# Will this change to a Trainium2 kernel pass its check?

The kernel runs 3 model parts in a row (beit, qwen317, starcoder3) on the 8 cores of one Trainium2 chip. It is written with Tile and Bass and kept as a source tree under src/, which a build step joins into one file. The check builds it, runs it in the instruction-level simulator with the race detector on, and compares the outputs with a reference. The source before the change passes.

## The change

~~~diff
--- a/src/schedule.py
+++ b/src/schedule.py
@@ -24,8 +24,8 @@
             begin(k)
             at = beit_front(k)
             at, turned = beit_handover(k, at)
-            at, attention_done, y0 = qwen_attention(k, at, turned)
-            at, y1 = qwen_mlp(k, at, attention_done, y0)
+            at, attention_done = qwen_attention(k, at, turned)
+            at, y1 = qwen_mlp(k, at, attention_done)
             star_mlp(k, at, y1)
             finish(k)
         with tc.If(nc.sync.partition_id() == 0):
@@ -163,17 +163,13 @@
     at = q_tok.enter_sum(k, at, 1, 11)
     warm(k, at.n, 2)
     at = q_tok.enter_finish(k, at, 1, 14)
-    at = b_mlp.leave(k, at, (12,), (0, 1, 2))
-    at = rows(k, at, t.by[:], t.brows[:], (s.nd, at.dve), (by_act, by_act))
-    return at, done, (at.n - 2, at.n - 1)
-def qwen_mlp(k, at, attention_done, y0):
+    return at, done
+def qwen_mlp(k, at, attention_done):
     nc, s, t = k.nc, k.s, k.t
     nc.sync.wait_ge(*attention_done)
     stream.issue(k, qwen.loads(k, 4, (s.got[14], 16)))
     stream.issue(k, star.loads(k, 0, ()))
     stream.issue(k, star.loads(k, 1, ()))
-    nc.gpsimd.wait_ge(s.got[14], 16)
-    publish(k, 19, k.y[0], t.brows[:], y0)
     ups = []
     for m in range(2):
         w = at.w
@@ -182,6 +178,10 @@
                 q_mlp.block(k, w + i, w, m, i, h, 13 + m)
         at = at._replace(w=w + 2)
         ups.append(w + 1)
+        if m == 0:
+            at = b_mlp.leave(k, at, (12,), (0, 1, 2))
+            at = rows(k, at, t.by[:], t.brows[:], (s.nd, at.dve), (by_act, by_dve))
+            publish(k, 19, k.y[0], t.brows[:], (at.n - 2, at.n - 1))
     for part in (2, 3):
         stream.issue(k, star.loads(k, part, ((s.pw, 2 * at.w), (s.got[18], 16))))
     nc.gpsimd.wait_ge(s.sent[12], 16)
~~~

## Review

The change moves b_mlp.leave, rows and publish 19 from before the MLP loop into its first pass. What do lines 1 to 80 of src/schedule.py show about the kernel's phases and imports?

~~~text
$ cat -n src/schedule.py | sed -n '1,80p'
1	from types import SimpleNamespace
2	from src.beit import attention as b_attn, mlp as b_mlp, plan as beit, qkv as b_qkv, residual as b_res
3	from src.common import arena, consts, exchange, norm, sems, stream, vectors
4	from src.common.evac import by_act, by_dve
5	from src.common.gains import merge, scale
6	from src.common.rows import rows
7	from src.common.stream import landed
8	from src.common.types import At, BF, F32
9	from src.common.warm import warm
10	from src.qwen317 import attention as q_attn, mlp as q_mlp, plan as qwen, qkv as q_qkv, tables, tokens as q_tok
11	from src.starcoder3 import mlp as s_mlp, plan as star, tokens as s_tok
12	def run(tc, ins, outs):
13	    nc = tc.nc
14	    base = -(-nc.sbuf_base // 32) * 32
15	    with nc.sbuf_tensor("arena", [128, arena.SBUF // 2], BF), nc.psum_tensor("psum", [128, 4096], F32) as psum:
16	        t = arena.place(nc, base, consts.ROWS + beit.ROWS + qwen.ROWS + star.ROWS)
17	        k = SimpleNamespace(tc=tc, nc=nc, ins=ins, outs=outs, s=sems.take(tc), t=t, psum=psum, load={}, dmas=0)
18	        k.y = [nc.dram_tensor(f"y{i}", list(outs[i].shape), BF) for i in range(2)]
19	        done = {(k.s.end, 4): [v[:] for n, v in vars(t).items() if n[:4] != "sout" and n not in star.UNDER_OUT] + [psum[:, :]]}
20	        done |= {(k.s.got[21], 16): [getattr(t, n)[:] for n in star.UNDER_OUT]}
21	        done |= {(k.s.got[19 + i], 16): [k.y[i][:, :]] for i in range(2)}
22	        done |= {(k.s.got[27 + i], 16): [getattr(t, f"sout{i}")[:]] for i in range(6)}
23	        with tc.tile_critical(name="layers", done=done):
24	            begin(k)
25	            at = beit_front(k)
26	            at, turned = beit_handover(k, at)
27	            at, attention_done, y0 = qwen_attention(k, at, turned)
28	            at, y1 = qwen_mlp(k, at, attention_done, y0)
29	            star_mlp(k, at, y1)
30	            finish(k)
31	        with tc.If(nc.sync.partition_id() == 0):
32	            for i in range(2):
33	                nc.sync.dma_start(outs[i][:, :], k.y[i][:, :])
34	            for m in range(2):
35	                for i in range(3):
36	                    nc.sync.dma_start(outs[2][128 * m:128 * m + 128, 1024 * i:1024 * i + 1024], getattr(t, f"sout{3 * m + i}")[:])
37	def finish(k):
38	    nc, s = k.nc, k.s
39	    for x in range(33):
40	        if x not in (7, 9):
41	            nc.gpsimd.wait_ge(s.sent[x], 16)
42	    for c in range(2):
43	        nc.gpsimd.wait_ge(s.credit_sent[c], 16)
44	    for eng in (nc.tensor, nc.scalar, nc.vector, nc.gpsimd):
45	        eng.drain().then_inc(s.end, 1)
46	def begin(k):
47	    nc, s, t = k.nc, k.s, k.t
48	    stream.issue(k, beit.loads(k, 0))
49	    vectors.load(k, nc.scalar, s.vec, t.bvec, [f"beit_{n}" for n in beit.VECTORS[:2]])
50	    for i, n in enumerate("qkv"):
51	        nc.scalar.dma_start(t.bbias[:, i * 128:i * 128 + 128], k.ins[f"beit_b_{n}"][:].unsqueeze(0)).then_inc(s.vec, 16)
52	    norm.table(k)
53	    consts.build(k)
54	    nc.tensor.wait_ge(s.cp, 2)
55	    nc.tensor.wait_ge(s.cd, 6)
56	    warm(k, 0, 20)
57	    vectors.load(k, nc.gpsimd, s.vec2, t.bvec[:, 16:], [f"beit_{n}" for n in beit.VECTORS[2:]])
58	    nc.gpsimd.dma_start(t.brow[:], k.ins["beit_b_up"][:].unsqueeze(0)).then_inc(s.vec2, 16)
59	    vectors.load(k, nc.gpsimd, s.vec2, t.qvec, qwen.VECTORS)
60	    qwen.small(k, nc.gpsimd)
61	    nc.gpsimd.dma_start(t.srow[:], k.ins["starcoder3_b_up"][:].unsqueeze(0)).then_inc(s.vec2, 16)
62	    k.pid = nc.sync.partition_id()
63	    stream.issue(k, beit.loads(k, 1))
64	    stream.issue(k, qwen.loads(k, 0))
65	    stream.issue(k, beit.mlp_loads(k))
66	    for part in (1, 2, 3):
67	        stream.issue(k, qwen.loads(k, part), 2)
68	def beit_front(k):
69	    nc, s, t = k.nc, k.s, k.t
70	    at, turned = b_qkv.run(k, At())
71	    b_qkv.vectors(k)
72	    tables.vectors(k)
73	    at = b_res.start(k, at)
74	    nc.gpsimd.wait_ge(s.pn, at.n)
75	    exchange.grant(k, 0)
76	    nc.gpsimd.wait_ge(s.credit[0], 16)
77	    b_attn.ready(k, turned)
78	    return b_attn.run(k, at, (3, 4, 0, 1, 2), {3: (0, (3,)), 4: (1, (4,)), 2: (2, (0, 1, 2))}, {})
79	def beit_handover(k, at):
80	    nc, s, t = k.nc, k.s, k.t
~~~

Lines 1 to 80 showed one critical section named layers, with manual semaphores, and finish waiting on sent semaphores. What do lines 79 to 158 of src/schedule.py show of the order of the phases around qwen_attention?

~~~text
$ cat -n src/schedule.py | sed -n '79,158p'
79	def beit_handover(k, at):
80	    nc, s, t = k.nc, k.s, k.t
81	    last, rest, made, w, g = (3, 4), (0, 1, 2), [], t.qqkv_w, qwen.vec(k, "qwen317_g_a")
82	    for eng in (nc.scalar, nc.vector):
83	        eng.wait_ge(s.cd, 13)
84	        landed(k, eng, "qwq", "qwk", "qwv")
85	    scale(k, w, g, 8)
86	    at = b_mlp.enter_sum(k, at, (0, 1), last)
87	    warm(k, at.n, 2)
88	    at = b_mlp.enter_center(k, at, last)
89	    warm(k, at.n, 2)
90	    at = b_mlp.enter_finish(k, at, 3, last)
91	    merge(k, w, 8, range(3))
92	    warm(k, at.n, 3)
93	    at = b_mlp.enter_sum(k, at, (2,), rest)
94	    warm(k, at.n, 3)
95	    nc.tensor.wait_ge(s.vec2, b_qkv.VEC2)
96	    at = b_mlp.enter_center(k, at, rest)
97	    warm(k, at.n, 2)
98	    made.append(at.n)
99	    at = b_mlp.up(k, at, 3, 3)
100	    at = b_mlp.enter_finish(k, at, 4, rest)
101	    b_mlp.activate(k, 0, made[0])
102	    made.append(at.n)
103	    at = b_mlp.up(k, at, 4, 3)
104	    b_mlp.activate(k, 1, made[1])
105	    for i, m in enumerate(last):
106	        at = mlp_down(k, at, m, i, made[i], i)
107	        b_mlp.send(k, 5 + i, (m,), (at.w - 1,))
108	    merge(k, w, 8, range(3, 8))
109	    tables.build(k)
110	    y = t.by[:, 48:, :]
111	    norm.table(k)
112	    warm(k, at.n, 4)
113	    at = b_mlp.leave(k, at, (5, 6), last)
114	    at = norm.rms_sum(k, at, y)
115	    warm(k, at.n, 4)
116	    at = q_tok.arrive(k, at, 8, y)
117	    for m in (0, 1):
118	        made.append(at.n)
119	        at = b_mlp.up(k, at, m, 4)
120	        b_mlp.activate(k, 2 + m, made[2 + m])
121	    at = mlp_down(k, at, 0, 2, made[2], 2)
122	    norm.table(k)
123	    n = at.n
124	    return b_mlp.turn(k, at, 3, made[3]), n
125	def mlp_down(k, at, m, i, made, sent):
126	    n = at.n
127	    at = b_mlp.turn(k, at, i, made)
128	    return b_mlp.down(k, at, m, i, n, sent)
129	def qwen_attention(k, at, turned):
130	    nc, s, t = k.nc, k.s, k.t
131	    u, before = at.soft, at.n - 1
132	    at = q_qkv.product(k, at, 0, 8)
133	    at = q_qkv.rotate(k, at, 0)
134	    at = b_mlp.down(k, at, 1, 3, turned, 2)
135	    warm(k, at.n, 4)
136	    for m in range(2):
137	        n = at.n
138	        if m == 1:
139	            at = q_qkv.product(k, at, 1, 8)
140	            at = q_qkv.rotate(k, at, 1)
141	            warm(k, at.n, 8)
142	            n = at.n
143	        at = q_qkv.turn(k, at, m)
144	        warm(k, at.n, 3)
145	        at = q_attn.score(k, at, m, n)
146	        warm(k, at.n, 6)
147	        at = q_attn.mix(k, at, m, u + 2 * m)
148	        warm(k, at.n, 2)
149	        if m == 0:
150	            for eng in (nc.scalar, nc.vector):
151	                for x in (5, 6):
152	                    eng.wait_ge(s.sent[x], 16)
153	        at = q_attn.project(k, at, m, at.n - 1, 10 + m)
154	    done, n = (s.pw, 2 * at.w), at.n
155	    at = b_mlp.up(k, at, 2, 4)
156	    at = q_tok.enter_sum(k, at, 0, 10)
157	    warm(k, at.n, 2)
158	    at = q_tok.enter_finish(k, at, 0, 13)
~~~

The earlier lines showed the phase order in run and the manual semaphores in finish. What do lines 159 to 238 of src/schedule.py show of the code that the change moves and of what follows it?

~~~text
$ cat -n src/schedule.py | sed -n '159,238p'
159	    b_mlp.activate(k, 4, n, before)
160	    at = mlp_down(k, at, 2, 4, n, 2)
161	    b_mlp.send(k, 12, (0, 1, 2), [at.w - 1])
162	    norm.table(k)
163	    at = q_tok.enter_sum(k, at, 1, 11)
164	    warm(k, at.n, 2)
165	    at = q_tok.enter_finish(k, at, 1, 14)
166	    at = b_mlp.leave(k, at, (12,), (0, 1, 2))
167	    at = rows(k, at, t.by[:], t.brows[:], (s.nd, at.dve), (by_act, by_act))
168	    return at, done, (at.n - 2, at.n - 1)
169	def qwen_mlp(k, at, attention_done, y0):
170	    nc, s, t = k.nc, k.s, k.t
171	    nc.sync.wait_ge(*attention_done)
172	    stream.issue(k, qwen.loads(k, 4, (s.got[14], 16)))
173	    stream.issue(k, star.loads(k, 0, ()))
174	    stream.issue(k, star.loads(k, 1, ()))
175	    nc.gpsimd.wait_ge(s.got[14], 16)
176	    publish(k, 19, k.y[0], t.brows[:], y0)
177	    ups = []
178	    for m in range(2):
179	        w = at.w
180	        for i in range(2):
181	            for h in range(2):
182	                q_mlp.block(k, w + i, w, m, i, h, 13 + m)
183	        at = at._replace(w=w + 2)
184	        ups.append(w + 1)
185	    for part in (2, 3):
186	        stream.issue(k, star.loads(k, part, ((s.pw, 2 * at.w), (s.got[18], 16))))
187	    nc.gpsimd.wait_ge(s.sent[12], 16)
188	    for m in range(2):
189	        at = q_mlp.down(k, at, m, ups[m], 10 + m)
190	        q_attn.send(k, 15 + m, m, (at.w - 2, at.w - 1))
191	    nc.gpsimd.wait_ge(s.pw, 2 * at.w)
192	    exchange.grant(k, 1)
193	    norm.table(k)
194	    for m in range(2):
195	        warm(k, at.n, 5)
196	        n = at.n
197	        at = s_tok.arrive_sum(k, q_tok.leave(k, at, m, 15 + m), m, n)
198	        warm(k, at.n, 3)
199	        at = s_tok.arrive_center(k, at, m)
200	        warm(k, at.n, 3)
201	        at = s_tok.arrive_finish(k, at, m, 17 + m)
202	    at = rows(k, at, t.qy[:], t.qrows[:32, :2048], (s.fn[n % 4], n // 4 + 1), (by_act, by_act))
203	    for n in (at.n - 4, at.n - 3):
204	        nc.scalar.wait_ge(s.fn[n % 4], n // 4 + 1)
205	    nc.scalar.copy(t.qrows[:32, 2048:], t.qrows[:32, :1024]).then_inc(s.res2, 1)
206	    return at, range(at.n - 4, at.n)
207	def publish(k, x, y, out, ends):
208	    for n in ends:
209	        k.nc.gpsimd.wait_ge(k.s.fn[n % 4], n // 4 + 1)
210	    exchange.gather_rows(k, x, y[:, :].rearrange("(m r p) f -> m r p f", p=16, r=8), out)
211	def star_mlp(k, at, y1):
212	    nc, s, t = k.nc, k.s, k.t
213	    w = at.w
214	    for m in range(2):
215	        for h in range(2):
216	            s_mlp.block(k, w + m, m, h, 17 + m)
217	    at = at._replace(w=w + 2)
218	    for eng in (nc.scalar, nc.vector):
219	        for x in (15, 16):
220	            eng.wait_ge(s.sent[x], 16)
221	    nc.gpsimd.wait_ge(s.credit[1], 16)
222	    landed(k, nc.tensor, "sbias")
223	    nc.tensor.wait_ge(s.res2, 1)
224	    for m in range(2):
225	        n = at.n
226	        at = s_mlp.turn(k, at, m, w + m)
227	        for i in range(3):
228	            at = s_mlp.down(k, at, m, i, n, 21 + 3 * m + i)
229	            if m == 1:
230	                at = s_tok.leave(k, at, 0, i, 21 + i, 27 + i)
231	        if m == 0:
232	            publish(k, 20, k.y[1], t.qrows[:32, :2048], y1)
233	    for i in range(3):
234	        at = s_tok.leave(k, at, 1, i, 24 + i, 30 + i)
~~~

Lines 154 to 206 showed that leave, rows and publish 19 stood before both block passes, and that gpsimd waited on got[14] there. What do lines 1 to 70 of src/common/rows.py show of the slots, banks and counters that rows uses?

~~~text
$ cat -n src/common/rows.py | sed -n '1,70p'
1	from src.common.arena import narrow
2	def rows(k, at, y, out, ready, copies):
3	    nc, s = k.nc, k.s
4	    _, t, c = y.shape
5	    nc.tensor.wait_ge(*ready)
6	    for i in range(c // 4):
7	        n, h, half = at.n + i, i // 2, i % 2
8	        nc.tensor.wait_ge(s.fn[n % 4], n // 4)
9	        for j in range(8):
10	            last = nc.tensor.matmul(narrow(k, n)[:t, j::8], y[:, :, h * 8 + j], k.t.ident[:, 64 * half:64 * half + 64], start=True, stop=True)
11	        last.then_inc(s.pn, 1)
12	        copies[i % 2](k, out[:, i * 512:i * 512 + 512], narrow(k, n)[:t, :], (s.pn, n + 1), s.fn[n % 4])
13	    return at._replace(n=at.n + c // 4)
~~~

The earlier lines showed b_mlp.leave called with (12,) and (0, 1, 2) for the BEiT result. What do lines 1 to 80 of src/beit/mlp.py show of the waits and writes of leave, up, turn, down and send?

~~~text
$ cat -n src/beit/mlp.py | sed -n '1,80p'
1	from src.beit import residual
2	from src.beit.plan import tiles_of, vec
3	from src.common import exchange, norm
4	from src.common.arena import narrow, narrow16, wide
5	from src.common.evac import by_act, by_dve
6	from src.common.matmul import accumulate, flip, fold
7	from src.common.stream import landed
8	from src.common.types import AF
9	def own(k, tiles):
10	    return slice(16 * tiles[0], 16 * tiles[-1] + 16)
11	def enter_sum(k, at, x_in, tiles):
12	    nc, t, n, o = k.nc, k.t, at.n, own(k, tiles)
13	    for x in x_in:
14	        nc.tensor.wait_ge(k.s.got[x], 16)
15	    sums = fold(k, n, [tiles_of(k, "bgot", (m,))[:, 0, :] for m in tiles], 8)
16	    at = residual.add(k, at._replace(n=n + 1), n, sums, "ls_a", o.start, o.stop, t.bxt[:, o, :])
17	    return norm.ln_sum(k, at, t.bxt[:, o, :])
18	def enter_center(k, at, tiles):
19	    return norm.ln_center(k, at, k.t.bxt[:, own(k, tiles), :], 1024)
20	def enter_finish(k, at, x, tiles):
21	    nc, s, t, o = k.nc, k.s, k.t, own(k, tiles)
22	    at = norm.ln_finish(k, at, vec(k, "g_m"), vec(k, "b_m"), 1024, 0, t.bhs[:, o, :])
23	    nc.gpsimd.wait_ge(s.nd, at.dve)
24	    exchange.gather(k, x, tiles_of(k, "bhall", tiles).rearrange("p (m r t) c -> p m r (t c)", r=8, t=16),
25	                    t.bhs[:, o, :].rearrange("p (m t) c -> p m (t c)", t=16))
26	    return residual.add_bias(k, at, o.start, o.stop)
27	def up(k, at, m, x):
28	    nc, s, t, n = k.nc, k.s, k.t, at.n
29	    nc.tensor.wait_ge(s.got[x], 16)
30	    landed(k, nc.tensor, "bup_w")
31	    nc.tensor.wait_ge(s.fn[n % 4], n // 4)
32	    accumulate(k, narrow(k, n), lambda j: tiles_of(k, "bhall", (m,))[:, :, j], lambda j: t.bup_w[:, j, :], 8, t.brow[:]).then_inc(s.pn, 1)
33	    return at._replace(n=n + 1)
34	def activate(k, i, n, after=None):
35	    nc, s = k.nc, k.s
36	    if after is not None:
37	        nc.scalar.wait_ge(s.pn, after + 1)
38	    nc.scalar.wait_ge(s.pn, n + 1)
39	    nc.scalar.activation(k.t.bhr[:, i % 2, :], narrow(k, n), AF.Gelu_apprx_tanh).then_inc(s.fn[n % 4], 1)
40	def turn(k, at, i, made):
41	    n = at.n
42	    k.nc.tensor.wait_ge(k.s.fn[made % 4], made // 4 + 1)
43	    flip(k, n, k.t.bhr[:, i % 2, :], 4)
44	    by_dve(k, k.t.bhidt[:, i % 2, :], narrow16(k, n)[:, :512], (k.s.pn, n + 1), k.s.fn[n % 4])
45	    return at._replace(n=n + 1)
46	def down(k, at, m, i, turned, sent):
47	    nc, s, t, w = k.nc, k.s, k.t, at.w
48	    landed(k, nc.tensor, "bdown_w")
49	    nc.tensor.wait_ge(s.fn[turned % 4], turned // 4 + 1)
50	    nc.tensor.wait_ge(s.fw[w % 2], 2 * (w // 2))
51	    for h in range(2):
52	        cols = slice(h * 512, h * 512 + 512)
53	        accumulate(k, wide(k, w)[:, cols], lambda c: t.bhidt[:, i % 2, c * 128:c * 128 + 128], lambda c: t.bdown_w[:, c, cols], 4).then_inc(s.pw, 1)
54	        (nc.scalar if h else nc.vector).wait_ge(s.sent[sent], 16)
55	        (by_act if h else by_dve)(k, tiles_of(k, "bpart", (m,))[:, 0, cols], wide(k, w)[:, cols], (s.pw, 2 * w + 1 + h), s.fw[w % 2])
56	    return at._replace(w=w + 1)
57	def send(k, x, tiles, ends):
58	    for w in ends:
59	        k.nc.gpsimd.wait_ge(k.s.fw[w % 2], 2 * (w // 2) + 2)
60	    exchange.scatter(k, x, tiles_of(k, "bgot", tiles), tiles_of(k, "bpart", tiles))
61	def leave(k, at, x_in, tiles):
62	    t, n, o = k.t, at.n, own(k, tiles)
63	    for x in x_in:
64	        k.nc.tensor.wait_ge(k.s.got[x], 16)
65	    sums = fold(k, n, [tiles_of(k, "bgot", (m,))[:, 0, :] for m in tiles], 8)
66	    return residual.add(k, at._replace(n=n + 1), n, sums, "ls_m", o.start, o.stop, t.by[:, o, :])
~~~

The earlier lines showed q_mlp.block called with w plus i, w, m, i, h and 13 plus m. What do lines 1 to 80 of src/qwen317/mlp.py show of its banks, semaphores and waits?

~~~text
$ cat -n src/qwen317/mlp.py | sed -n '1,80p'
1	from src.common.arena import narrow16, wide
2	from src.common.evac import by_act, by_dve
3	from src.common.matmul import accumulate, accumulate_begin, flip
4	from src.common.stream import landed
5	from src.common.types import AF, OP
6	from src.qwen317.plan import part
7	def block(k, w, w_gate, m, i, h, x, between=None):
8	    nc, s, t = k.nc, k.s, k.t
9	    bank, cols = wide(k, w)[:, 512 * h:512 * h + 384], slice(384 * h, 384 * h + 384)
10	    if h == 0:
11	        nc.tensor.wait_ge(s.got[x], 16)
12	        landed(k, nc.tensor, *(("qwgate",), ("qwup0", "qwup1"))[i])
13	        nc.tensor.wait_ge(s.fw[w % 2], 2 * (w // 2))
14	    left, right = lambda j: t.qhall[:, m * 128:m * 128 + 128, j], lambda j: t.qgu_w[:, i, j, cols]
15	    if between is not None:
16	        accumulate_begin(k, bank, left, right, 8)
17	        between()
18	    accumulate(k, bank, left, right, 16, first=8 * (between is not None)).then_inc(s.pw, 1)
19	    if i == 0:
20	        nc.scalar.wait_ge(s.pw, 2 * w + 1 + h)
21	        nc.scalar.activation(t.qact[:, m, cols], bank, AF.Silu).then_inc(s.fw[w % 2], 1)
22	    else:
23	        nc.vector.wait_ge(s.fw[w_gate % 2], 2 * (w_gate // 2) + 2)
24	        nc.vector.wait_ge(s.pw, 2 * w + 1 + h)
25	        nc.vector.tensor_tensor(t.qhr[:, m, cols], t.qact[:, m, cols], bank, op=OP.mult).then_inc(s.fw[w % 2], 1)
26	def down(k, at, m, made, sent):
27	    nc, s, t, n = k.nc, k.s, k.t, at.n
28	    nc.tensor.wait_ge(s.fw[made % 2], 2 * (made // 2) + 2)
29	    flip(k, n, t.qhr[:, m, :], 6)
30	    by_dve(k, t.qhidt[:, m, :], narrow16(k, n)[:, :768], (s.pn, n + 1), s.fn[n % 4])
31	    landed(k, nc.tensor, "qdown")
32	    nc.tensor.wait_ge(s.fn[n % 4], n // 4 + 1)
33	    nc.scalar.wait_ge(s.sent[sent], 16)
34	    nc.vector.wait_ge(s.sent[sent], 16)
35	    for i in range(2):
36	        w = at.w + i
37	        nc.tensor.wait_ge(s.fw[w % 2], 2 * (w // 2))
38	        for h in range(2):
39	            cols, half = slice(1024 * i + 512 * h, 1024 * i + 512 * h + 512), slice(512 * h, 512 * h + 512)
40	            accumulate(k, wide(k, w)[:, half], lambda c: t.qhidt[:, m, c * 128:c * 128 + 128], lambda c: t.qdown_w[:, c, cols], 6).then_inc(s.pw, 1)
41	            (by_act if h else by_dve)(k, part(k, m)[:, cols], wide(k, w)[:, half], (s.pw, 2 * w + 1 + h), s.fw[w % 2])
42	    return at._replace(n=n + 1, w=at.w + 2)
~~~

The earlier lines showed that arena.place lays out the tiles of all the layers. What do lines 1 to 80 of src/common/arena.py show of how placement works and what it checks?

~~~text
$ cat -n src/common/arena.py | sed -n '1,80p'
1	from types import SimpleNamespace
2	from src.common.types import BF, F32
3	SBUF = 212_640
4	FIXED, BEIT_W, ACTS, QWEN_W = 0, 18_432, 43_008, 113_664
5	def stack(offset, born, dies, *items):
6	    rows = []
7	    for name, shape, dtype in items:
8	        size = 4 if dtype is F32 else 2
9	        for d in shape[1:]:
10	            size *= d
11	        rows.append((name, shape, dtype, offset, -(-size // 32) * 32, born, dies))
12	        offset += -(-size // 32) * 32
13	    return rows
14	def check(rows):
15	    for i, (name, _, _, at, size, born, dies) in enumerate(rows):
16	        assert at + size <= SBUF, (name, at + size)
17	        for other, _, _, at2, size2, born2, dies2 in rows[:i]:
18	            assert name != other and (at + size <= at2 or at2 + size2 <= at or dies < born2 or dies2 < born), (name, other)
19	def place(nc, base, rows):
20	    check(rows)
21	    return SimpleNamespace(**{name: nc.alloc_sbuf_tensor_at(name, shape, dtype, offset=base + at) for name, shape, dtype, at, *_ in rows})
22	def wide(k, w):
23	    return k.psum[:, w % 2 * 1024:w % 2 * 1024 + 1024]
24	def narrow(k, n):
25	    b = 4 + n % 4
26	    return k.psum[:, b * 512:b * 512 + 512]
27	def narrow16(k, n):
28	    return narrow(k, n).bitcast(BF)
~~~

arena.check keeps tiles apart by offset or by born and dies phases, wide uses banks 0 to 3 and narrow banks 4 to 7. Open hazards: Qwen loads landing on BEiT tiles, the fn counts, the dropped gpsimd wait on got[14]. arena.place receives beit.ROWS among others. What do lines 1 to 80 of src/beit/plan.py show of the offsets and lifetimes of the BEiT tiles?

~~~text
$ cat -n src/beit/plan.py | sed -n '1,80p'
1	from concourse import bass
2	from src.common import arena
3	from src.common.arena import stack
4	from src.common.stream import by_features, by_rows
5	from src.common.types import BF, F32
6	VECTORS = ("g_a", "b_a", "b_o", "ls_a", "g_m", "b_m", "b_down", "ls_m")
7	ROWS = [
8	    *stack(1_920, 0, 9, ("bvec", [128, 64], BF), ("bvecf", [128, 64], F32), ("lsbo", [128, 8], F32), ("lsbd", [128, 8], F32),
9	           ("mx", [128, 4], F32), ("rs", [128, 4], F32), ("nsum", [128, 48], F32), ("nrstd", [128, 48], F32),
10	           ("bst", [128, 2, 2, 6], F32), ("bmv", [128, 5, 2], F32), ("brs", [128, 5], F32), ("brow", [1, 512], BF)),
11	    *stack(arena.BEIT_W, 0, 1, ("bqkv_w", [128, 3, 8, 128], BF), ("bo_w", [128, 1024], BF)),
12	    *stack(arena.BEIT_W + 8_192, 0, 4, ("bup_w", [128, 8, 512], BF), ("bdown_w", [128, 4, 1024], BF)),
13	    *stack(arena.ACTS, 0, 0, ("bx", [128, 5, 1024], BF), ("bh0", [128, 8, 640], BF), ("bxn", [128, 2, 1024], BF)),
14	    *stack(arena.ACTS, 1, 5, ("bgot_r", [128, 3, 1024], BF)),
15	    *stack(arena.ACTS + 6_144, 1, 2, ("bgot_l", [128, 2, 1024], BF)),
16	    *stack(arena.ACTS + 10_240, 1, 4, ("bhall_r", [128, 384, 8], BF)),
17	    *stack(arena.ACTS + 16_384, 1, 2, ("bhall_l", [128, 256, 8], BF)),
18	    *stack(arena.ACTS + 20_480, 1, 1, ("bpts", [128, 2, 640], BF), ("bmix", [128, 128], BF)),
19	    *stack(arena.ACTS + 24_576, 0, 4, ("bpart_r", [128, 3, 1024], BF)),
20	    *stack(arena.ACTS + 30_720, 0, 2, ("bpart_l", [128, 2, 1024], BF)),
21	    *stack(arena.ACTS + 34_816, 0, 5, ("bxt", [128, 80, 8], F32)),
22	    *stack(arena.ACTS + 37_376, 0, 4, ("bhs", [128, 80, 8], BF)),
23	    *stack(arena.ACTS + 38_656, 0, 1, ("bqkv", [128, 5, 384], BF), ("bqkt", [128, 3, 640], BF), ("bpos", [128, 2, 1152], BF), ("bp", [128, 2, 2, 640], BF)),
24	    *stack(arena.ACTS + 38_656, 2, 4, ("bhr", [128, 2, 512], BF), ("bhidt", [128, 2, 512], BF)),
25	    *stack(arena.ACTS + 56_064, 0, 0, ("bxr", [80, 1024], BF), ("bbias", [1, 384], BF)),
26	    *stack(12_288, 0, 0, ("bbiasf", [128, 384], F32)),
27	    *stack(arena.ACTS + 56_064, 1, 7, ("nx", [128, 512], F32), ("nsq", [128, 512], F32)),
28	    *stack(16_384, 2, 9, ("by", [128, 80, 8], BF)),
29	    *stack(arena.ACTS + 60_160, 5, 9, ("brows", [80, 1024], BF)),
30	]
31	def loads(k, part):
32	    ins, t = k.ins, k.t
33	    x = lambda m: (f"bx{m}", [(t.bx[:, m, :], ins["beit_x"][m * 128:m * 128 + 128, :])], None)
34	    if part == 0:
35	        yield x(0)
36	        yield x(1)
37	        for i, n in enumerate("qkv"):
38	            yield f"bw{n}", [(t.bqkv_w[:, i], ins[f"beit_w_{n}"].rearrange("(p j) n -> p j n", j=8))], None
39	        for m in range(2, 5):
40	            yield x(m)
41	        return
42	    yield "bxr", [(t.bxr[16 * m:16 * m + 16, :], ins["beit_x"][bass.ds(k.pid * 16 + m * 128, 16), :]) for m in range(5)], None
43	    rows = [ins["beit_pos_bias"][e:e + 1, 0:1152] for e in range(2)]
44	    yield "bpos", [(t.bpos[:, e, :], bass.AP(row.tensor, row.offset, [[1, 128], [1, 1152]])) for e, row in enumerate(rows)], None
45	    yield "bo_w", [(t.bo_w[:], ins["beit_w_o"][:, :])], None
46	def mlp_loads(k):
47	    ins, t = k.ins, k.t
48	    yield "bup_w", by_features(t.bup_w, ins["beit_w_up"], 0), None
49	    yield "bdown_w", by_rows(t.bdown_w, ins["beit_w_down"], 1024), None
50	def vec(k, name, f32=True):
51	    i = VECTORS.index(name)
52	    return (k.t.bvecf if f32 else k.t.bvec)[:, 8 * i:8 * i + 8]
53	def tiles_of(k, name, tiles):
54	    last = tiles[0] >= 3
55	    whole = getattr(k.t, f"{name}_{'l' if last else 'r'}")[:]
56	    size = whole.shape[1] // (2 if last else 3)
57	    a = tiles[0] - 3 * last
58	    return whole[:, a * size:(a + len(tiles)) * size, :]
~~~

qwen_mlp issues qwen.loads part 4 behind got[14]. What do lines 1 to 80 of src/qwen317/plan.py show of the offsets, lifetimes and guards of the Qwen tiles?

~~~text
$ cat -n src/qwen317/plan.py | sed -n '1,80p'
1	from src.common import arena
2	from src.common.arena import stack
3	from src.common.stream import by_features, by_rows
4	from src.common.types import BF, F32
5	VECTORS = ("qwen317_g_a", "qwen317_g_m", "starcoder3_g_m", "starcoder3_b_m")
6	STARTS = (0, 16, 32, 56, 80)
7	A = arena.ACTS
8	ROWS = [
9	    *stack(4_096, 0, 9, ("qvec", [128, 80], BF), ("qvecf", [128, 80], F32), ("qms", [128, 2, 3], F32), ("qy", [128, 32, 16], BF)),
10	    *stack(arena.QWEN_W, 0, 3, ("qqkv_w", [128, 16, 512], BF), ("qo_w", [128, 2, 2048], BF)),
11	    *stack(arena.QWEN_W + 24_576, 0, 5, ("qgu_w", [128, 2, 16, 768], BF)),
12	    *stack(arena.QWEN_W + 73_728, 4, 5, ("qdown_w", [128, 6, 2048], BF)),
13	    *stack(arena.QWEN_W + 73_728, 2, 3, ("qn", [128, 2, 3, 128], F32), ("qsw", [128, 2, 3, 128], F32), ("qrot", [128, 2, 384], BF),
14	           ("qjunk", [128, 2, 3, 128], BF), ("qv", [128, 2, 3, 128], F32), ("qkt", [128, 3, 256], BF), ("qval", [128, 2, 128], BF),
15	           ("qp", [128, 4, 256], BF), ("qpts", [128, 2, 512], BF), ("qmix", [128, 2, 256], BF)),
16	    *stack(A + 62_720, 0, 3, ("qcg", [128, 2, 3, 128], F32), ("qsg", [128, 2, 3, 128], F32), ("qcs", [128, 2, 2, 64], BF), ("qg", [128, 2, 128], BF)),
17	    *stack(A + 62_720, 5, 9, ("qrows", [33, 3072], BF)),
18	    *stack(6_400, 2, 3, ("qz", [128, 256, 8], BF)),
19	    *stack(A + 42_752, 4, 5, ("qhall", [128, 256, 16], BF)),
20	    *stack(A + 50_944, 2, 5, ("qhs", [128, 32, 16], BF), ("qzs", [128, 32, 8], BF)),
21	    *stack(A + 52_480, 2, 6, ("qx", [128, 32, 16], F32)),
22	    *stack(A + 16_384, 3, 6, ("qgot", [128, 2, 2048], BF)),
23	    *stack(A + 30_720, 3, 6, ("qpart0", [128, 2048], BF)),
24	    *stack(A + 6_144, 3, 6, ("qpart1", [128, 2048], BF)),
25	    *stack(arena.BEIT_W, 5, 5, ("qact", [128, 2, 768], F32), ("qhr", [128, 2, 768], BF), ("qhidt", [128, 2, 768], BF)),
26	]
27	def loads(k, part, gate=None):
28	    ins, t = k.ins, k.t
29	    half = lambda i, n, h: by_features(t.qgu_w[:, i, 8 * h:8 * h + 8, :], ins[f"qwen317_w_{n}"], h)
30	    if part == 0:
31	        for n, a, b in (("q", 0, 256), ("k", 256, 384), ("v", 384, 512)):
32	            w = ins[f"qwen317_w_{n}"].rearrange("(h p j) n -> h p j n", p=128, j=8)
33	            yield f"qw{n}", [(t.qqkv_w[:, 8 * h:8 * h + 8, a:b], w[h]) for h in range(2)], gate
34	    elif part == 1:
35	        yield "qo_w", by_rows(t.qo_w, ins["qwen317_w_o"], 1024), gate
36	        yield "qwgate", half(0, "gate", 0) + half(0, "gate", 1), gate
37	    elif part < 4:
38	        yield f"qwup{part - 2}", half(1, "up", part - 2), gate
39	    else:
40	        yield "qdown", by_rows(t.qdown_w, ins["qwen317_w_down"], 1024), gate
41	def small(k, eng):
42	    ins, t, sem = k.ins, k.t, k.s.vec2
43	    for i, n in enumerate(("cos", "sin")):
44	        eng.dma_start(t.qcs[:, i], ins[f"qwen317_{n}"].rearrange("(m t) d -> t m d", t=128)).then_inc(sem, 16)
45	    for i, n in enumerate(("g_qn", "g_kn")):
46	        eng.dma_start(t.qg[:, i], ins[f"qwen317_{n}"][:].unsqueeze(0).to_broadcast([128, 128])).then_inc(sem, 16)
47	def vec(k, name):
48	    i = VECTORS.index(name)
49	    return k.t.qvecf[:, STARTS[i]:STARTS[i + 1]]
50	def part(k, m):
51	    return (k.t.qpart0, k.t.qpart1)[m]
~~~

Offsets put brows at ACTS+60160 for 2048 bytes, past nsq ending at ACTS+60160 and before qrows at ACTS+62720. The change replaces by_act with by_dve for the second copy in rows. What do lines 1 to 40 of src/common/evac.py show of the waits and increments of both?

~~~text
$ cat -n src/common/evac.py | sed -n '1,40p'
1	def by_act(k, out, bank, full, free):
2	    k.nc.scalar.wait_ge(*full)
3	    k.nc.scalar.copy(out, bank).then_inc(free, 1)
4	def by_dve(k, out, bank, full, free):
5	    k.nc.vector.wait_ge(*full)
6	    k.nc.vector.tensor_copy(out, bank).then_inc(free, 1)
~~~

The Qwen entry steps stand before the moved code and share the engines with it. What do lines 1 to 80 of src/qwen317/tokens.py show of the exchange 13 and 14 gathers and of the counts they leave?

~~~text
$ cat -n src/qwen317/tokens.py | sed -n '1,80p'
1	from src.common import exchange, norm
2	from src.common.matmul import fold
3	from src.common.types import OP
4	from src.qwen317.plan import vec
5	def arrive(k, at, x, y):
6	    nc, s, t = k.nc, k.s, k.t
7	    at = norm.rms_finish(k, at, y, None, 1024, 0, t.qzs[:])
8	    nc.gpsimd.wait_ge(s.nd, at.dve)
9	    exchange.gather(k, x, spread(t.qz[:]), t.qzs[:].rearrange("p (m t) c -> p m (t c)", t=16))
10	    nc.vector.tensor_copy(t.qx[:].rearrange("p t (h j) -> p t h j", h=2), y.unsqueeze(2).to_broadcast([128, 32, 2, 8])).then_inc(s.nd, 1)
11	    return at._replace(dve=at.dve + 1)
12	def enter_sum(k, at, m, x):
13	    nc, s, t, n = k.nc, k.s, k.t, at.n
14	    own = slice(16 * m, 16 * m + 16)
15	    nc.tensor.wait_ge(s.got[x], 16)
16	    sums = fold(k, n, [t.qgot[:, m, :]], 16)
17	    nc.vector.wait_ge(s.nd, at.dve)
18	    nc.vector.wait_ge(s.pn, n + 1)
19	    nc.vector.tensor_tensor(t.qx[:, own, :], t.qx[:, own, :], sums, op=OP.add).then_inc(s.fn[n % 4], 1)
20	    nc.vector.wait_ge(s.fn[n % 4], n // 4 + 1)
21	    return norm.rms_sum(k, at._replace(n=n + 1), t.qx[:, own, :])
22	def enter_finish(k, at, m, x):
23	    nc, s, t = k.nc, k.s, k.t
24	    own = slice(16 * m, 16 * m + 16)
25	    at = norm.rms_finish(k, at, t.qx[:, own, :], vec(k, "qwen317_g_m"), 2048, 0, t.qhs[:, own, :])
26	    nc.gpsimd.wait_ge(s.nd, at.dve)
27	    exchange.gather(k, x, spread(t.qhall[:])[:, m:m + 1], t.qhs[:, own, :].rearrange("p (m t) c -> p m (t c)", t=16))
28	    return at
29	def leave(k, at, m, x_in):
30	    nc, s, t, n = k.nc, k.s, k.t, at.n
31	    own = slice(16 * m, 16 * m + 16)
32	    nc.tensor.wait_ge(s.got[x_in], 16)
33	    sums = fold(k, n, [t.qgot[:, m, :]], 16)
34	    nc.vector.wait_ge(s.pn, n + 1)
35	    nc.vector.tensor_tensor(t.qy[:, own, :], t.qx[:, own, :], sums, op=OP.add).then_inc(s.fn[n % 4], 1)
36	    nc.vector.wait_ge(s.fn[n % 4], n // 4 + 1)
37	    return at._replace(n=n + 1)
38	def spread(hall):
39	    return hall.rearrange("p (m r t) c -> p m r (t c)", r=8, t=16)
~~~

schedule.py sends exchanges 10, 11, 15 and 16 through q_attn, and the dropped got[14] wait may have covered its reuse of qgot. What do lines 30 to 75 of src/qwen317/attention.py show of project and send?

~~~text
$ cat -n src/qwen317/attention.py | sed -n '30,75p'
30	        for r in range(b):
31	            i = (e * b + r) * 128
32	            last = nc.tensor.transpose(bank[:, i:i + 128], t.qp[:, 2 * m + e, r * 128:r * 128 + 128], t.ident[:])
33	    last.then_inc(s.pn, 1)
34	    by_act(k, t.qpts[:, m, :256 * b], bank[:, :256 * b], (s.pn, n + 1), s.fn[n % 4])
35	    warm(k, n + 1, 3)
36	    nc.tensor.wait_ge(s.fn[n % 4], n // 4 + 1)
37	    for e in range(2):
38	        for r in range(b):
39	            i = (e * b + r) * 128
40	            last = nc.tensor.matmul(narrow(k, n + 1)[:, e * 128:e * 128 + 128], t.qval[:, r, :], t.qpts[:, m, i:i + 128], start=r == 0, stop=r == m)
41	    last.then_inc(s.pn, 1)
42	    by_act(k, t.qmix[:, m, :], narrow(k, n + 1)[:, :256], (s.pn, n + 2), s.fn[(n + 1) % 4])
43	    return at._replace(n=n + 2)
44	def project(k, at, m, mixed, x):
45	    nc, s, t = k.nc, k.s, k.t
46	    landed(k, nc.tensor, "qo_w")
47	    nc.tensor.wait_ge(s.fn[mixed % 4], mixed // 4 + 1)
48	    for i in range(2):
49	        w = at.w + i
50	        nc.tensor.wait_ge(s.fw[w % 2], 2 * (w // 2))
51	        for h in range(2):
52	            cols, half = slice(1024 * i + 512 * h, 1024 * i + 512 * h + 512), slice(512 * h, 512 * h + 512)
53	            accumulate(k, wide(k, w)[:, half], lambda e: t.qmix[:, m, e * 128:e * 128 + 128], lambda e: t.qo_w[:, e, cols], 2).then_inc(s.pw, 1)
54	            (by_act if h else by_dve)(k, part(k, m)[:, cols], wide(k, w)[:, half], (s.pw, 2 * w + 1 + h), s.fw[w % 2])
55	    send(k, x, m, (at.w, at.w + 1))
56	    return at._replace(w=at.w + 2)
57	def send(k, x, m, ends):
58	    for w in ends:
59	        k.nc.gpsimd.wait_ge(k.s.fw[w % 2], 2 * (w // 2) + 2)
60	    exchange.scatter(k, x, k.t.qgot[:, m:m + 1, :], part(k, m)[:].unsqueeze(1))
~~~

Lines 44 to 60 of attention.py showed project and send waiting on fw. Does the changed kernel pass the check?

## Verdict

1. The change moves b_mlp.leave, rows and publish 19 behind the first q_mlp.block pass, gives the second rows copy to DVE, and drops the gpsimd wait on got[14].
2. Memory: brows takes ACTS+60160 to ACTS+62208, between nsq and qrows. by, bgot_r and bxt do not meet qact, qhr or qdown_w.
3. Banks: blocks use wide banks 0 to 3, rows narrow banks 4 to 7. rows waits on fn before writing; the numbering of n is unchanged.
4. Counts: by_act and by_dve both wait on pn and add one to the fn that rows passes for that copy, whichever engine makes it; publish waits on both copies. rows waits on nd before reading by.
5. Queues: the first pass needs got[13], leave got[12]. Gathers 13 and 14 and send 12 precede publish on gpsimd, so no cycle forms.
6. Weightiest risk: send 15 overwriting a remote qgot still being read. It waits on fw from q_mlp.down, which follows the second pass on the tensor engine, where block waits on got[14]. Each core's gather 14 follows its folds of both qgot slots. Ordered.
7. Publish 19 writes y0, which run reads after got[19].

Forecast: passes.

## The check

~~~text
tile_stack_beit_qwen317_starcoder3.py: 33 modules, 1300 lines
Relative error of output 0 in the simulator: 3.371e-03
Relative error of output 1 in the simulator: 4.970e-03
Relative error of output 2 in the simulator: 5.536e-03
1 passed
~~~

## What the pass rests on

The changed kernel passed, with relative errors of 3.371e-03, 4.970e-03 and 5.536e-03. The gpsimd wait on the second copy alone covers the DVE half of brows on the lines read. Does the check report a race on brows when publish 19 waits only on the first copy?

publish 19 waits on fn for at.n - 2, the copy by_act writes into columns 0 to 511 of brows, and for at.n - 1, the copy by_dve writes into columns 512 to 1023. The first copy's increment says nothing of the second copy. The fn wait for at.n - 1 is the order between that write and the read by gather_rows. Without it, gpsimd can start exchange 19 before the vector copy ends, so the kernel should fail on brows by a data race or by a read of unwritten bytes.

~~~diff
--- a/src/schedule.py
+++ b/src/schedule.py
@@ -181,7 +181,7 @@
         if m == 0:
             at = b_mlp.leave(k, at, (12,), (0, 1, 2))
             at = rows(k, at, t.by[:], t.brows[:], (s.nd, at.dve), (by_act, by_dve))
-            publish(k, 19, k.y[0], t.brows[:], (at.n - 2, at.n - 1))
+            publish(k, 19, k.y[0], t.brows[:], (at.n - 2,))
     for part in (2, 3):
         stream.issue(k, star.loads(k, part, ((s.pw, 2 * at.w), (s.got[18], 16))))
     nc.gpsimd.wait_ge(s.sent[12], 16)
~~~

The build should succeed and the run should fail at exchange 19 on brows, likely with RaceCondition between the vector copy and the gpsimd transfer, or else with a read of uninitialized bytes in columns 512 to 1023.

~~~text
tile_stack_beit_qwen317_starcoder3.py: 33 modules, 1300 lines
E   concourse.bass_interp.WorkerFailure: Worker process crashed during simulation: 1 (exit code 1), 3 (exit code 1), 4 (exit code 1), 5 (exit code 1), 6 (exit code 1), 7 (exit code 1), 8 (exit code 1)
E   Worker 1 raised RuntimeError: Attempt to read data for sbuf tensor timed_kernel/brows_143 (id: 56) accessed memory that's partially uninitialized [len(self.mem_ids) = 110]
E   caused by RuntimeError: in instruction I-2195: OpDebugInfo(OpDebugInfoData { op_name: None, tensorizer_id: None, filename: Some("tile_stack_beit_qwen317_starcoder3.py"), lineno: Some(245), bass_funcname: Some("common_exchange__gather_rows"), kernel_name: Some("test_tile_stack_beit_qwen317_starcoder3:timed_kernel"), 
E   (The other workers' errors are in this exception's `raised`, and on stderr.)
1 failed
~~~

## Why

In src/schedule.py, publish makes gpsimd wait on fn for both copies that rows makes into brows, before gather_rows starts exchange 19. by_act and by_dve in src/common/evac.py each add one to the semaphore passed to them, here fn, so giving the second copy to the vector engine keeps that order. The changed kernel passed; with the wait for at.n - 1 removed, worker 1 reported a partially uninitialized read of brows in gather_rows. The runs do not isolate the move behind the first q_mlp.block pass or the dropped gpsimd wait on got[14]; on the printed lines, the tensor engine still waits on got[14] before the work that send 15 waits for. In these runs, exchange 19 held when gpsimd waited for both copies into brows and failed when it waited for the first alone.

Read before the verdict: src/schedule.py:1-80, src/schedule.py:79-158, src/schedule.py:159-238, src/common/rows.py:1-70, src/beit/mlp.py:1-80, src/qwen317/mlp.py:1-80, src/common/arena.py:1-80, src/beit/plan.py:1-80, src/qwen317/plan.py:1-80, src/common/evac.py:1-40, src/qwen317/tokens.py:1-80, src/qwen317/attention.py:30-75.
